# Will this change to a Trainium2 kernel pass its check?

The kernel runs 3 model parts in a row (fnetl, yuan, dsdec) on the 8 cores of one Trainium2 chip. It is written with Tile and Bass and kept as a source tree under src/, which a build step joins into one file. The check builds it, runs it in the instruction-level simulator with the race detector on, and compares the outputs with a reference. The source before the change passes.

## The change

~~~diff
--- a/src/common/pe.py
+++ b/src/common/pe.py
@@ -7,4 +7,9 @@
         nc.tensor.matmul(out, lhsT=lhsT, rhs=rhs, start=opens, stop=True, skip_group_check=True)
 def flip(nc, out, block, ident):
     nc.tensor.transpose(out, block, ident)
+def keep_warm(nc, a, n):
+    bank = a.bank((128, 4, 128))
+    ones = a["ones"][:].unsqueeze(1).to_broadcast([128, 4, 128])
+    for _ in range(n):
+        nc.tensor.matmul(bank[:], lhsT=a["ident"][:], rhs=ones, start=True, stop=True)
 
--- a/src/common/places.py
+++ b/src/common/places.py
@@ -1,32 +1,33 @@
 PLACES = {
-    "ones": 0, "d_new": 256, "d_mix": 256, "d_pall": 256, "f_sin_t": 1280, "y_cos": 1280, "y_pta": 1280,
-    "y_sqa": 1280, "y_h2a": 1280, "d_qn": 1280, "d_krrow": 1280, "d_p": 1280, "y_stb": 1408, "y_sin": 1920,
-    "d_h": 2432, "y_mask": 2560, "vec_rows": 2816, "d_qr": 3200, "d_krraw": 3200, "d_rope_vec": 3328, "d_pnew": 3392,
-    "f_cos_d.3": 3584, "y_twice": 3584, "f_cen": 3584, "y_xallb": 3584, "y_partb0": 6400, "f_w_down.0": 7680,
-    "y_n": 7680, "d_hid": 11136, "d_yT": 11136, "y_rot": 11776, "y_xa": 11776, "y_wg.0": 12032, "y_partb1": 12032,
-    "y_recvb0": 16768, "d_y": 16768, "y_wg.1": 17536, "y_recvb1": 21504, "y_wg.2": 23040, "d_h4": 26240,
-    "y_tail": 26240, "y_wg.3": 28544, "d_x4": 30336, "y_rows": 31872, "d_part": 33408, "y_wu.0": 34048,
-    "ident": 39552, "y_wo.0": 39808, "d_wo.0": 39808, "d_wo.1": 41856, "d_qrp": 43904, "d_pdiag": 43904,
-    "y_wu.2": 44096, "f_g_b": 49600, "y_mixa": 49600, "d_wo.3": 49600, "y_mixb": 49856, "y_sta": 50880,
-    "y_wu.3": 51648, "f_w_down.1": 57152, "y_wd.0": 57152, "f_w_up.0": 61248, "y_wd.1": 63296, "f_w_up.1": 65344,
-    "f_all0": 69440, "y_wd.2": 69440, "f_xT0": 74560, "y_cos_rows": 75200, "y_cos_rest": 75456, "power": 75584,
-    "f_all1": 75648, "y_wd.3": 75648, "f_xT1": 80768, "y_sin_rows": 81408, "y_sin_rest": 81664, "f_recv0": 81792,
-    "y_h": 81792, "d_lat.0": 81792, "d_wd.0": 81792, "f_recv1": 87040, "d_wd.1": 87936, "d_lat.1": 89984,
-    "y_hall": 92288, "d_opart": 94080, "f_cos_d.0": 97408, "f_part0": 97408, "y_xb": 98176, "parts_in": 99200,
-    "d_turn": 101504, "d_rope_rows": 101760, "vec_raw": 102016, "f_b_b": 102528, "d_which": 105344, "y_wq.0": 105408,
-    "y_ptb": 105408, "d_latT.0": 105408, "d_wu.2": 105408, "y_wk.0": 109504, "d_pT": 110912, "d_wd.2": 110912,
-    "f_cos_d.1": 113600, "f_hid": 113600, "y_mallb": 113600, "d_lat.2": 113600, "d_wd.3": 117056, "f_cos_d.2": 117696,
-    "y_wo.1": 121792, "d_latT.1": 121792, "d_wu.0": 123200, "y_wk.1": 125888, "d_wuk": 125888, "y_sqb": 125888,
-    "d_ctx": 128704, "onesf": 129984, "y_wv.0": 130496, "d_wq.0": 130496, "d_wg.0": 130496, "y_wq.1": 134592,
-    "d_wg.1": 136000, "d_wq.1": 136640, "y_wv.1": 138688, "d_krT": 141504, "d_newT": 141568, "vec": 142784,
-    "f_sin_d.0": 142976, "y_stalla": 142976, "f_y": 143232, "y_hid": 143232, "f_part1": 145280, "y_v": 145280,
-    "f_sin_d.1": 147072, "d_wuv": 147072, "y_malla": 149120, "d_latT.2": 149120, "d_wu.3": 149120,
-    "f_sin_d.2": 151168, "y_res": 151168, "y_q": 152448, "y_k": 153728, "f_res": 155264, "y_hsend": 156672,
-    "y_wu.1": 157312, "f_sin_d.3": 162816, "y_rsend": 162816, "d_wo.2": 162816, "y_xalla": 164864, "d_rope": 166912,
-    "d_wg.2": 166912, "y_resin": 167168, "d_wkv": 167168, "f_x.0": 168448, "d_rotn": 169600, "f_x.1": 170496,
-    "d_wg.3": 172416, "f_x.2": 172544, "d_wukT": 172672, "f_x.3": 174592, "d_gc": 174720, "y_pa": 175744,
-    "f_cos_t": 176640, "f_x.4": 177920, "d_ctxall": 177920, "y_stallb": 178304, "d_x": 179328, "vec_blocks": 180096,
-    "f_own": 180288, "d_sq": 180288, "d_rotT": 181056, "d_wu.1": 181056, "f_mixed": 182336, "f_n": 184896,
-    "d_ql": 187200, "d_qsend": 187968, "f_turned": 188544, "d_qrecv": 188544,
+    "d_rope": 0, "d_wg.3": 0, "d_part": 0, "f_xT3": 256, "f_cen": 256, "y_v": 256, "d_wukT": 256, "d_krrow": 256,
+    "d_krraw": 384, "f_all0": 576, "y_tail": 768, "d_yT": 768, "d_y": 1536, "y_pta": 1792, "y_sqa": 1792,
+    "y_h2a": 2304, "y_stb": 2304, "y_k": 2560, "f_cos_d.1": 3136, "y_twice": 3136, "d_h": 3328, "y_pa": 4096,
+    "y_hsend": 4352, "y_mixa": 4352, "y_ptb": 4608, "d_qn": 4864, "y_rsend": 4992, "d_qr": 4992, "y_xb": 5504,
+    "y_sin": 6272, "y_sqb": 6528, "d_wo.2": 6528, "d_hid": 6528, "d_x4": 6848, "y_n": 6912, "d_turn": 7232,
+    "f_xT1": 7488, "y_res": 7552, "f_sin_d.2": 7808, "f_hid": 7808, "d_h4": 8384, "y_rows": 8384, "d_wo.3": 8576,
+    "y_sta": 8832, "y_q": 9088, "d_wkv": 10624, "d_wg.0": 10624, "f_cos_d.2": 11904, "f_part3": 12928,
+    "y_mixb": 13056, "d_rotn": 13056, "y_malla": 14080, "y_sin_rest": 16000, "d_qrp": 16128, "d_pdiag": 16128,
+    "d_opart": 16128, "d_which": 16320, "f_mixed": 16384, "d_wq.0": 16384, "d_newT": 16384, "d_krT": 16448,
+    "d_wg.2": 16896, "f_all3": 18944, "f_x.0": 21504, "d_p": 22400, "d_mix": 22400, "y_recvb1": 22400, "d_gc": 22528,
+    "y_rot": 23552, "vec_rows": 23808, "vec_raw": 24320, "d_rope_vec": 24448, "y_wu.2": 24512, "f_x.1": 30016,
+    "f_part1": 30016, "y_wd.1": 30016, "f_sin_d.0": 32064, "f_part2": 32576, "y_sin_rows": 36160, "d_qrecv": 36160,
+    "y_recvb0": 36160, "f_xT2": 36416, "y_wu.3": 36736, "y_partb0": 40896, "y_wu.1": 42240, "f_x.2": 47744,
+    "parts_in": 47744, "f_g_b": 49792, "f_own": 51840, "y_wv.1": 53888, "y_xa": 53888, "d_lat.0": 54144,
+    "d_wd.2": 54144, "y_wk.0": 57984, "y_cos_rows": 62080, "y_wo.1": 62336, "d_x": 62336, "d_latT.1": 63104,
+    "d_wu.3": 63104, "y_wo.0": 66432, "d_pT": 68608, "d_ctx": 70144, "f_w_up.1": 70528, "f_part0": 70528,
+    "y_wd.0": 71296, "f_b_b": 74624, "f_xT0": 76672, "y_cos_rest": 76992, "d_rope_rows": 77120, "y_wg.2": 77440,
+    "d_pall": 77440, "d_qsend": 82944, "y_wg.0": 83520, "y_partb1": 83584, "ones": 89024, "y_hall": 89280,
+    "d_rotT": 89280, "d_wu.0": 89280, "f_x.4": 94400, "y_cos": 94400, "y_xalla": 95424, "f_turned": 96448,
+    "d_wuv": 97472, "f_cos_t": 98048, "onesf": 99520, "y_wu.0": 100032, "f_recv2": 105536, "y_stalla": 105536,
+    "y_h": 105792, "d_lat.2": 105792, "d_wd.1": 105792, "f_sin_d.1": 108224, "f_res": 112320, "y_mask": 113728,
+    "y_wg.3": 113984, "y_wv.0": 119488, "y_wd.2": 119488, "f_x.3": 123584, "power": 125632, "vec": 125696,
+    "f_w_down.0": 125888, "y_xallb": 125888, "f_all1": 129984, "f_sin_t": 132544, "y_wq.0": 134080, "y_wd.3": 134080,
+    "f_cos_d.0": 138176, "d_wuk": 140224, "d_wo.1": 140224, "f_cos_d.3": 142272, "d_ctxall": 142272,
+    "y_mallb": 142656, "d_latT.2": 142656, "d_wu.2": 142656, "f_recv3": 146368, "f_all2": 149056, "f_y": 150848,
+    "y_hid": 150848, "f_w_up.0": 151616, "y_stallb": 154688, "ident": 155712, "f_w_down.1": 155968, "d_wq.1": 155968,
+    "d_wg.1": 155968, "f_n": 160064, "vec_blocks": 162112, "f_recv0": 162304, "d_sq": 162304, "d_wo.0": 163072,
+    "y_wg.1": 165120, "d_new": 170624, "d_wd.3": 170624, "d_pnew": 171648, "d_ql": 171840, "y_wq.1": 172608,
+    "d_lat.1": 172608, "y_resin": 176704, "d_wd.0": 176768, "f_sin_d.3": 177984, "d_latT.0": 180800,
+    "f_recv1": 182080, "d_wu.1": 182912, "y_wk.1": 184768,
 }
 
--- a/src/dsdec/plan.py
+++ b/src/dsdec/plan.py
@@ -18,12 +18,12 @@
     p.add("d_latT", (P, B, CT, S), ("y_gu", "d_in", "d_q"), "d_attn", parts=B)
     p.add("d_rotn", (P, B, ST, ROT), "d_in", "d_q")
     p.add("d_rotT", (ROT, B, S), "d_q", "d_attn")
-    p.add("d_wuk", (P, CT, HEADS, P), "y_attn", "y_gu")
+    p.add("d_wuk", (P, CT, HEADS, P), "f_out", "y_gu")
     p.add("d_wukT", (P, HEADS, C), "y_gu", "d_q")
-    p.add("d_wuv", (P, CT, HEADS, P), "y_attn", "d_mix")
-    p.add("d_wq", (P, KT, HEADS * 192), "y_attn", "d_q", parts=2)
-    p.add("d_wkv", (P, KT * KVC + P - KVC), "y_attn", "d_q")
-    p.add("d_gc", (B, C), "y_attn", "d_kv")
+    p.add("d_wuv", (P, CT, HEADS, P), "f_out", "d_mix")
+    p.add("d_wq", (P, KT, HEADS * 192), "f_out", "d_q", parts=2)
+    p.add("d_wkv", (P, KT * KVC + P - KVC), "y_qkv", "d_q")
+    p.add("d_gc", (B, C), "f_out", "d_kv")
     p.add("d_wo", (P, HEADS, D), "d_in", "d_mix", parts=4, axis=2)
     p.add("d_wg", (P, KT, HIDC), ("d_kv", "d_kv", "d_attn", "d_attn"), "d_gu", parts=4)
     p.add("d_wu", (P, KT, HIDC), "d_ctx", "d_gu", parts=4)
@@ -75,8 +75,10 @@
     s.add("d_gc", ins["dsdec_g_c"].rearrange("(o d) -> o d", o=1).to_broadcast([B, C]))
 def output(s, ins):
     by_columns(s, ins, "d_wo", "dsdec_w_o", 2, 4)
-def mlp(s, ins):
+def gate_weights(s, ins):
     by_block(s, ins, "d_wg", "dsdec_w_gate", 2)
+def up_weights(s, ins):
     by_block(s, ins, "d_wu", "dsdec_w_up", 2)
+def down_weights(s, ins):
     by_columns(s, ins, "d_wd", "dsdec_w_down", 6, 4)
 
--- a/src/fnetl/config.py
+++ b/src/fnetl/config.py
@@ -7,7 +7,7 @@
 DT = D // 128
 HT = HIDC // 128
 HALF = T // 2
-CHUNKS = 2
+CHUNKS = 4
 PAD = 128 - ROWS
 KC = DT // CHUNKS
 
--- a/src/fnetl/finish.py
+++ b/src/fnetl/finish.py
@@ -4,12 +4,14 @@
 from src.common.pe import weave
 from src.fnetl.config import CHUNKS, DT, KC, ROWS
 def add_up(nc, a, waits):
-    halves = [a.bank((P, KC, P)) for _ in range(CHUNKS)]
+    halves = [a.bank((P, 4, P)) for _ in range(2)]
     block = lambda name, i: a[name][:, ROWS * i : ROWS * i + P]
-    weave(nc, [(bank[:, j, :], block("f_res", KC * c + j), a["ident"][:], j == 0) for c, bank in enumerate(halves) for j in range(KC)])
-    for c, bank in enumerate(halves):
+    weave(nc, [(halves[k // 4][:, k % 4, :], block("f_res", k), a["ident"][:], k % 4 == 0) for k in range(DT)])
+    for c in range(CHUNKS):
         waits[c]()
-        weave(nc, [(bank[:, j, :], block(f"f_recv{c}", KC * r + j), a["ident"][:], False) for j in range(KC) for r in range(8)])
+        for j in range(KC):
+            k = KC * c + j
+            weave(nc, [(halves[k // 4][:, k % 4, :], block(f"f_recv{c}", KC * r + j), a["ident"][:], False) for r in range(8)])
     return halves
 def pads(nc, a):
     nc.gpsimd.memset(a["f_res"][:, DT * ROWS :], 0.0)
@@ -19,7 +21,7 @@
     nc = tc.nc
     halves = add_up(nc, a, waits)
     mean, rstd = layer_stats(nc, a, pool, [b[:ROWS].rearrange("p j c -> p (j c)") for b in halves], ROWS, EPS)
-    natural = lambda name, c: a[name][:].rearrange("t (p k) -> t p k", k=DT)[:, :, KC * c : KC * c + KC]
+    natural = lambda name, c: a[name][:].rearrange("t (p k) -> t p k", k=DT)[:, :, 4 * c : 4 * c + 4]
     for c, bank in enumerate(halves):
         rows = bank[:ROWS].rearrange("t k p -> t p k")
         nc.vector.scalar_tensor_tensor(natural("f_cen", c), rows, mean, natural("f_g_b", c), ALU.subtract, ALU.mult)
--- a/src/schedule.py
+++ b/src/schedule.py
@@ -1,10 +1,11 @@
 from concourse import bass
 from src.common import consts
 from src.common.arena import Arena, Plan, Scratch
-from src.common.base import BF16, ENGINES
+from src.common.base import BF16, ENGINES, F32
 from src.common.exchange import exchange
 from src.common.first import to_first
 from src.common.ordering import Filler
+from src.common.pe import keep_warm
 from src.common.softmax import normalized
 from src.common.stream import Stream
 from src.dsdec import attend as dattend, cache, newkey, output, query, tables as dtables
@@ -50,6 +51,7 @@
         tables.masks(tc, a)
         dtables.build(tc, a)
         tables.ropes(tc, a)
+        keep_warm(nc, a, 12)
         fmlp.up(tc, a, gated_waits(s, ex, 0, "x1", a[f"f_all{CHUNKS - 1}"][:], "f_dft"))
         s.advance("f_up")
         for c in range(CHUNKS):
@@ -70,18 +72,22 @@
         for i in (4, 5):
             ex.wait(i)
         to_first(tc, ex, 6, y0[:, :], lambda r: y0[80 * r : 80 * r + 80, :], a["f_y"][:])
+    keep_warm(nc, a, 14)
     s.gate("y0", a["y_hall"][:], "f_out")
 def mlp_pieces(tc, a, ex, pool):
+    nc = tc.nc
     def project():
         ex.wait(2)
         oproj.run(tc, a, "b")
         ex.send(3, a["y_xallb"][:], a["y_xb"][:], GATHER, "R p m t -> S p R m t")
         ex.send(4, a["y_stallb"][:], a["y_stb"][:], GATHER, "R p t -> S (R p) t")
-    def scale():
+    def stats():
         ex.wait(3)
         ex.wait(4)
-        ymlp.scale_input(tc, a, pool, "b")
-    mlp, banks = [project, scale], {}
+        banks["rms"] = pool.tile([128, 256], F32, name="y_rmsb")
+        nc.scalar.copy(banks["rms"][:], ymlp.rms(tc, a, pool, "b")[:])
+    banks = {}
+    mlp = [project, stats] + [lambda i=i: ymlp.scale(tc, a, "b", banks["rms"], ymlp.SLOTS[4 * i : 4 * i + 4]) for i in range(4)]
     for j in range(6):
         mlp += [lambda j=j: ymlp.gate_b(tc, a, banks, j), lambda j=j: ymlp.up_b(tc, a, pool, banks, j)]
     return Filler(mlp + [lambda r=r, m=m: ymlp.down_b(tc, a, r, m) for m in range(2) for r in range(8)])
@@ -108,6 +114,7 @@
     attend.last_mix(nc, a, attend.last_weights(nc, a, pool, bank))
     ex.send(0, a["y_malla"][:], a["y_mixa"][:], GATHER, "R p m t -> S p R m t")
     attention.take(3)
+    keep_warm(nc, a, 8)
     s.advance("y_attn")
     ex.wait(0)
     oproj.run(tc, a, "a")
@@ -115,18 +122,19 @@
     ex.send(5, a["y_stalla"][:], a["y_sta"][:], GATHER, "R p t -> S (R p) t")
     attention.rest()
     ex.send(2, a["y_mallb"][:], a["y_mixb"][:], GATHER, "R p m t -> S p R m t")
+    keep_warm(nc, a, 8)
     s.advance("y_o")
     ex.wait(1)
     ex.wait(5)
     s.gate("x2", a["y_xalla"][:], "y_o")
-    ymlp.scale_input(tc, a, pool, "a")
+    ymlp.scale(tc, a, "a", ymlp.rms(tc, a, pool, "a"), ymlp.SLOTS)
     ymlp.gate_up_a(tc, a, pool)
-    cached.take(2)
+    cached.take(1)
     s.advance("y_gu")
     ymlp.down_a(tc, a)
     ex.send(6, a["parts_in"][:], a["y_pa"][:], GATHER, "R p k t -> S p R k t")
     mlp.take(1)
-    cached.take(3)
+    cached.take(4)
     s.advance("y_down")
     ex.wait(6)
     s.gate("x3", a["parts_in"][:], "y_down")
@@ -137,7 +145,7 @@
     query.run(tc, a, lambda: cached.take(2))
     ex.send(7, a["d_qrecv"][:], a["d_qsend"][:], TO_EACH, "R p S x -> S p R x")
     cached.rest()
-    mlp.take(1)
+    mlp.take(3)
     s.advance("d_q")
     ex.wait(7)
     s.gate("query", a["d_qrecv"][:], "d_q")
@@ -148,6 +156,7 @@
         dattend.scores(nc, a, banks, lo)
     newkey.columns(tc, a)
     dattend.scores(nc, a, banks, 1024)
+    mlp.take(1)
     s.advance("d_kv")
     normalized(nc, pool, banks, ROWS, SCALE)
     mlp.take(3)
@@ -158,13 +167,15 @@
     s.advance("d_ctx")
     mlp.take(3)
     ex.wait(8)
+    s.gate("ctx", a["d_ctxall"][:], "d_ctx")
     output.mix(tc, a)
     ex.send(9, a["parts_in"][:], a["d_opart"][:], GATHER, "R p k t -> S p R k t")
-    mlp.take(6)
+    mlp.take(4)
     s.advance("d_mix")
     ex.wait(9)
+    s.gate("x4", a["parts_in"][:], "d_mix")
 def ends(tc, a, s, ex, pool, mlp, y1, outs):
-    output.gate_up(tc, a, pool, lambda: mlp.take(4), lambda: mlp.take(2))
+    output.gate_up(tc, a, pool, lambda: mlp.take(7), lambda: mlp.take(2))
     s.advance("d_gu")
     output.down(tc, a)
     to_first(tc, ex, 3, a["d_pall"][:], lambda r: a["d_pall"][:, r], a["d_part"][:])
@@ -185,9 +196,9 @@
     yplan.gate_weights(s, ins)
     s.mark("y0")
     yplan.up_weights(s, ins)
+    dplan.projections(s, ins)
+    s.mark("x2")
     yplan.down_weights(s, ins)
-    s.mark("x2")
-    dplan.projections(s, ins)
     dplan.latents(s, ins, 0)
     dplan.latents(s, ins, 1)
     s.mark("x3")
@@ -195,7 +206,11 @@
     dplan.ropes(s, ins)
     dplan.output(s, ins)
     s.mark("query")
-    dplan.mlp(s, ins)
+    dplan.gate_weights(s, ins)
+    s.mark("ctx")
+    s.mark("x4")
+    dplan.up_weights(s, ins)
+    dplan.down_weights(s, ins)
 def program(tc, ins, outs):
     nc = tc.nc
     with tc.tile_pool(name="arena", bufs=1) as sbuf, tc.tile_pool(name="banks", bufs=8, space=bass.MemoryType.PSUM) as psum, tc.tile_pool(name="small", bufs=2) as small, tc.tile_pool(name="work", bufs=1) as work:
--- a/src/yuan/mlp.py
+++ b/src/yuan/mlp.py
@@ -6,7 +6,7 @@
 from src.yuan.config import BULK, D, GROUPS, HID, KT, T
 H2 = {"a": "y_h2a", "b": "y_xallb"}
 SLOTS = [(r, m) for r in range(8) for m in range(2)]
-def scale_input(tc, a, pool, g):
+def rms(tc, a, pool, g):
     nc = tc.nc
     n = GROUPS[g][1]
     rows, cols = min(n, P), (n + P - 1) // P
@@ -15,10 +15,11 @@
         chain(nc, total[:, i : i + 1], [(a[f"y_stall{g}"][:, P * i : P * i + rows], a["onesf"][:8, 0:1])])
     compact = pool.tile([rows, cols], F32, name=f"y_rms{g}")
     rsqrt(nc, a, compact[:], total[:], 1.0 / D, EPS)
-    everywhere = spread(nc, a, pool, compact, n)
-    for r, m in SLOTS:
+    return spread(nc, a, pool, compact, n)
+def scale(tc, a, g, everywhere, slots):
+    for r, m in slots:
         gain = column(a, "yuan_g_m", 2 * block_of(r) + m)
-        nc.vector.scalar_tensor_tensor(a[H2[g]][:, r, m, :], a[f"y_xall{g}"][:, r, m, :], gain, everywhere[:], ALU.mult, ALU.mult)
+        tc.nc.vector.scalar_tensor_tensor(a[H2[g]][:, r, m, :], a[f"y_xall{g}"][:, r, m, :], gain, everywhere[:], ALU.mult, ALU.mult)
 def products(nc, a, w, out, g, j):
     chain(nc, out, ((a.at(w, 2 * block_of(r) + m)[:, HID[j] : HID[j] + P], a[H2[g]][:, r, m, :]) for r, m in SLOTS))
 def gate_up_a(tc, a, pool):
--- a/src/yuan/plan.py
+++ b/src/yuan/plan.py
@@ -16,7 +16,7 @@
     p.add("y_wo", (P, KT, 256), "start", "y_down", parts=2)
     p.add("y_wg", (P, KT, HIDC), "start", "d_mix", parts=4)
     p.add("y_wu", (P, KT, HIDC), "start", "d_mix", parts=4)
-    p.add("y_wd", (P, 6, D), "f_out", "d_down", parts=4, axis=2)
+    p.add("y_wd", (P, 6, D), ("y_qkv", "y_qkv", "y_attn", "y_attn"), "d_down", parts=4, axis=2)
     for n in ("y_cos", "y_sin"):
         p.add(f"{n}_rows", (P, 2, 64), "start", "f_up")
         p.add(f"{n}_rest", (64, 64), "start", "f_up")
~~~

## Review

The change moves every SBUF offset, raises CHUNKS to 4, adds keep_warm matmuls, and splits weight loads. What do the lines of src/schedule.py say about the order of phases, waits and gates?

~~~text
$ cat -n src/schedule.py | sed -n '1,80p'
1	from concourse import bass
2	from src.common import consts
3	from src.common.arena import Arena, Plan, Scratch
4	from src.common.base import BF16, ENGINES
5	from src.common.exchange import exchange
6	from src.common.first import to_first
7	from src.common.ordering import Filler
8	from src.common.softmax import normalized
9	from src.common.stream import Stream
10	from src.dsdec import attend as dattend, cache, newkey, output, query, tables as dtables
11	from src.dsdec import plan as dplan
12	from src.dsdec.config import ROWS, SCALE
13	from src.fnetl import dft, finish as ffinish, mlp as fmlp
14	from src.fnetl import plan as fplan
15	from src.fnetl.config import CHUNKS
16	from src.yuan import attend, enter, finish as yfinish, mlp as ymlp, oproj, qkv, tables
17	from src.yuan import plan as yplan
18	STAGES = ("start", "f_dft", "f_up", "f_down", "f_out", "y_qkv", "y_attn", "y_o", "y_gu", "y_down",
19	          "d_in", "d_q", "d_kv", "d_attn", "d_ctx", "d_mix", "d_gu", "d_down", "b_rows", "d_out", "end")
20	GATHER, TO_EACH = "repeat", "rearrange"
21	def make_plan():
22	    p = Plan(STAGES)
23	    consts.plan(p, "start", "end")
24	    fplan.buffers(p)
25	    yplan.buffers(p)
26	    dplan.buffers(p)
27	    p.place()
28	    return p
29	def gated_waits(s, ex, first, mark, ap, stage):
30	    def last():
31	        ex.wait(first + CHUNKS - 1)
32	        s.gate(mark, ap, stage)
33	    return [lambda c=c: ex.wait(first + c) for c in range(CHUNKS - 1)] + [last]
34	def fnetl(tc, a, s, pool, ins, y0):
35	    nc = tc.nc
36	    outs_of = [a[f"f_all{c}"][:] for c in range(CHUNKS)] + [fmlp.received(a, c) for c in range(CHUNKS)]
37	    outs_of += [a["y_hall"][:], a["y_resin"][:], y0[:, :]]
38	    with exchange(tc, outs_of, len(outs_of)) as ex:
39	        dft.turn_tables(nc, a)
40	        dft.mix_positions(nc, a)
41	        halves = dft.mix_features(nc, a)
42	        consts.widen(tc, a)
43	        dft.norm(nc, a, pool, halves)
44	        for c in range(CHUNKS):
45	            dft.turn_norm(nc, a, c)
46	            ex.send(c, a[f"f_all{c}"][:], a[f"f_xT{c}"][:], GATHER, "R p k t -> S p R k t")
47	        dft.residual(nc, a)
48	        s.advance("f_dft")
49	        consts.turn_blocks(tc, a)
50	        tables.masks(tc, a)
51	        dtables.build(tc, a)
52	        tables.ropes(tc, a)
53	        fmlp.up(tc, a, gated_waits(s, ex, 0, "x1", a[f"f_all{CHUNKS - 1}"][:], "f_dft"))
54	        s.advance("f_up")
55	        for c in range(CHUNKS):
56	            fmlp.down(tc, a, c)
57	            flat = a[f"f_part{c}"][:].rearrange("p s k t -> p s (k t)")
58	            ex.send(CHUNKS + c, fmlp.received(a, c), flat, TO_EACH, "R p S x -> S p R x")
59	        s.advance("f_down")
60	        for k in range(8):
61	            qkv.fold(tc, a, "y_wq", k)
62	        ffinish.run(tc, a, pool, gated_waits(s, ex, CHUNKS, "parts", fmlp.received(a, CHUNKS - 1), "f_down"))
63	        enter.scaled(tc, a, pool)
64	        ex.send(4, a["y_hall"][:], a["y_hsend"][:], GATHER, "R p k t -> S p R k t")
65	        enter.residual(tc, a)
66	        ex.send(5, a["y_resin"][:].rearrange("p r m t -> p r (m t)"), a["y_rsend"][:].rearrange("p s d m t -> p (s d) (m t)"), TO_EACH, "R p S x -> S p R x")
67	        for w in "kv":
68	            for k in range(8):
69	                qkv.fold(tc, a, f"y_w{w}", k)
70	        for i in (4, 5):
71	            ex.wait(i)
72	        to_first(tc, ex, 6, y0[:, :], lambda r: y0[80 * r : 80 * r + 80, :], a["f_y"][:])
73	    s.gate("y0", a["y_hall"][:], "f_out")
74	def mlp_pieces(tc, a, ex, pool):
75	    def project():
76	        ex.wait(2)
77	        oproj.run(tc, a, "b")
78	        ex.send(3, a["y_xallb"][:], a["y_xb"][:], GATHER, "R p m t -> S p R m t")
79	        ex.send(4, a["y_stallb"][:], a["y_stb"][:], GATHER, "R p t -> S (R p) t")
80	    def scale():
~~~

Lines 62 to 72 of src/schedule.py keep the literal indices 4, 5 and 6, while with CHUNKS of 4 the sends of line 58 take 4 to 7; index reuse is the first hazard, moved bytes the second, weight loads and queue order the third. Which files make up src, exchange, arena and stream among them?

~~~text
$ wc -l src/*
    1 src/NAME
  206 src/build.py
   76 src/common/arena.py
   16 src/common/base.py
   55 src/common/consts.py
   20 src/common/exchange.py
   14 src/common/first.py
    6 src/common/gates.py
    5 src/common/halfturn.py
   32 src/common/norms.py
   10 src/common/ordering.py
    9 src/common/pe.py
   31 src/common/places.py
    9 src/common/rows.py
   26 src/common/softmax.py
   49 src/common/stream.py
   40 src/dsdec/attend.py
   26 src/dsdec/cache.py
   18 src/dsdec/config.py
   30 src/dsdec/newkey.py
   17 src/dsdec/normed.py
   44 src/dsdec/output.py
   81 src/dsdec/plan.py
   37 src/dsdec/query.py
   22 src/dsdec/tables.py
   12 src/fnetl/config.py
   53 src/fnetl/dft.py
   26 src/fnetl/finish.py
   27 src/fnetl/mlp.py
   49 src/fnetl/plan.py
    8 src/main.py
  229 src/schedule.py
   57 src/yuan/attend.py
   15 src/yuan/config.py
   24 src/yuan/enter.py
   29 src/yuan/finish.py
   51 src/yuan/mlp.py
   14 src/yuan/oproj.py
   78 src/yuan/plan.py
   46 src/yuan/qkv.py
   20 src/yuan/tables.py
 1618 total
~~~

The listing gave src/common/exchange.py with 20 lines. What does an index given to send and wait select there: a semaphore, a count, or both?

~~~text
$ cat -n src/common/exchange.py | sed -n '1,20p'
1	from contextlib import contextmanager
2	from src.common.base import ALL
3	class Exchange:
4	    def __init__(self, cc):
5	        self.cc, self.incs = cc, {}
6	    def send(self, i, out, src, kind, pattern):
7	        self.incs[i] = (self.cc.remote_dma_broadcast_einops(out, src, remote_sem=self.cc.sems[i], **{kind: pattern}), out)
8	    def wait(self, i):
9	        inc, out = self.incs[i]
10	        self.cc.wait_inc(self.cc.sems[i], inc, acquire=[out])
11	@contextmanager
12	def exchange(tc, outs, sends):
13	    with tc.collective(replica_groups=ALL, shared_outs=outs, sems=sends) as cc:
14	        yield Exchange(cc)
15	def share(tc, sends):
16	    with exchange(tc, [s[0] for s in sends], len(sends)) as ex:
17	        for i, one in enumerate(sends):
18	            ex.send(i, *one)
19	        for i in range(len(sends)):
20	            ex.wait(i)
~~~

The listing also gave src/common/first.py with 14 lines, which line 72 of src/schedule.py calls with index 6. Which semaphore and which wait does to_first use for its index?

~~~text
$ cat -n src/common/first.py | sed -n '1,14p'
1	from concourse import mybir
2	from concourse.replica_groups import get_dma_mask_from_physical, logical_to_physical_core_id
3	CORES_OF_NODE = 128
4	def route(arm):
5	    rank = arm.logical % 8
6	    first = logical_to_physical_core_id(arm.logical - rank, arm.node_id_4) % 8
7	    return rank, first, get_dma_mask_from_physical(arm.pa.phys, arm.pa.phys - arm.pa.pnc + first)
8	def to_first(tc, ex, i, out, slot, src):
9	    cc = ex.cc
10	    for arm in tc.SwitchCoreId([mybir.EngineType.Pool], n=CORES_OF_NODE):
11	        rank, first, mask = route(arm)
12	        cc.remote_dma(slot(rank), src, remote_sem=cc.sems[i], pid=first, routing_id=arm.pa.rid, dma_engine_mask=mask)
13	        if rank == 0:
14	            cc.wait_inc(cc.sems[i], 4 * 16 + 4 * 8, acquire=[out])
~~~

Lines 6 to 10 of exchange.py map an index to one semaphore, and lines 12 to 14 of first.py do likewise for index 6, so semaphores 4, 5 and 6 each serve two transfers under CHUNKS 4. Does src/common/arena.py check overlaps and lifetimes of the moved offsets itself?

~~~text
$ cat -n src/common/arena.py | sed -n '1,76p'
1	from src.common.base import BF16, F32, P
2	from src.common.places import PLACES
3	SBUF_BYTES = 188 * 1024
4	BANK_BYTES = 2048
5	BANKS = 8
6	def size_of(dtype):
7	    return 4 if dtype == F32 else 2
8	class Buffer:
9	    def __init__(self, name, shape, dtype, first, last):
10	        self.name, self.shape, self.dtype, self.first, self.last, self.at = name, list(shape), dtype, first, last, None
11	        n = size_of(dtype)
12	        for s in self.shape[1:]:
13	            n *= s
14	        self.bytes = (n + 63) // 64 * 64
15	    def meets(self, other):
16	        return self.first <= other.last and other.first <= self.last
17	class Plan:
18	    def __init__(self, stages):
19	        self.stages = {s: i for i, s in enumerate(stages)}
20	        self.buffers, self.parts = {}, {}
21	    def add(self, name, shape, first, last, dtype=BF16, parts=1, axis=1):
22	        assert name not in self.parts, name
23	        self.parts[name] = parts
24	        shape = list(shape)
25	        if parts > 1:
26	            assert shape[axis] % parts == 0
27	            shape[axis] //= parts
28	        for i in range(parts):
29	            one = f"{name}.{i}" if parts > 1 else name
30	            born = first[i] if isinstance(first, tuple) else first
31	            self.buffers[one] = Buffer(one, shape, dtype, self.stages[born], self.stages[last])
32	    def place(self):
33	        buffers = list(self.buffers.values())
34	        assert PLACES.keys() == self.buffers.keys(), sorted(PLACES.keys() ^ self.buffers.keys())
35	        for b in buffers:
36	            b.at = PLACES[b.name]
37	            assert b.at + b.bytes <= SBUF_BYTES, f"{b.name} ends at {b.at + b.bytes}"
38	        for i, b in enumerate(buffers):
39	            for o in buffers[:i]:
40	                assert not (b.meets(o) and b.at < o.at + o.bytes and o.at < b.at + b.bytes), f"{b.name} and {o.name} collide"
41	    def free_after(self, name):
42	        b = self.buffers[name]
43	        older = [o.last for o in self.buffers.values() if o is not b and o.at < b.at + b.bytes and b.at < o.at + o.bytes and o.last < b.first]
44	        return max(older, default=-1)
45	class Arena:
46	    def __init__(self, tc, plan, sbuf, psum):
47	        self.tc, self.plan, self.sbuf, self.psum, self.tiles = tc, plan, sbuf, psum, {}
48	    def __getitem__(self, name):
49	        if name not in self.tiles:
50	            b = self.plan.buffers[name]
51	            self.tiles[name] = self.sbuf.tile(b.shape, b.dtype, name=name, offset=b.at)
52	        return self.tiles[name]
53	    def at(self, name, k):
54	        parts = self.plan.parts[name]
55	        if parts == 1:
56	            return self[name][:, k]
57	        per = self.plan.buffers[f"{name}.0"].shape[1]
58	        return self[f"{name}.{k // per}"][:, k % per]
59	    def block(self, name, k, b, m):
60	        width = self.plan.buffers[f"{name}.0"].shape[2]
61	        lo = 256 * b % width + m
62	        return self[f"{name}.{256 * b // width}"][:, k, lo : lo + 255 : 2]
63	    def bank(self, shape, dtype=F32, name="bank"):
64	        n = 1
65	        for s in shape[1:]:
66	            n *= s
67	        assert n * size_of(dtype) <= BANK_BYTES and shape[0] <= P
68	        return self.psum.tile(list(shape), dtype, name=name, tag="bank")
69	class Scratch:
70	    def __init__(self, small, work):
71	        self.small, self.work = small, work
72	    def tile(self, shape, dtype, name):
73	        n = size_of(dtype)
74	        for s in shape[1:]:
75	            n *= s
76	        return (self.work if n > 1024 else self.small).tile(shape, dtype, name=name)
~~~

Lines 36 to 40 of arena.py assert every overlap of offsets against lifetimes. The marks and gates in src/schedule.py depend on src/common/stream.py. How does a gate at a mark release a load, and does an empty segment such as between ctx and x4 break it?

~~~text
$ cat -n src/common/stream.py | sed -n '1,49p'
1	from src.common.base import P
2	RING = 10
3	class Load:
4	    def __init__(self, name, pieces, clear):
5	        self.name, self.pieces, self.clear = name, pieces, clear
6	class Stream:
7	    def __init__(self, tc, arena):
8	        self.tc, self.nc, self.arena, self.queue, self.issued = tc, tc.nc, arena, [], 0
9	        self.ring = [tc.alloc_semaphore(f"stream_{i}") for i in range(RING)]
10	    def add(self, name, *pieces, clear=None):
11	        pieces = [q if isinstance(q, tuple) else (q, lambda t: t[:]) for q in pieces]
12	        self.queue.append(Load(name, pieces, clear))
13	    def mark(self, name):
14	        self.queue.append(name)
15	    def advance(self, stage):
16	        self.now = -1 if stage is None else self.arena.plan.stages[stage]
17	        while self.queue and not isinstance(self.queue[0], str) and self.arena.plan.free_after(self.queue[0].name) <= self.now:
18	            self.issue(self.queue.pop(0))
19	    def gate(self, name, ap, stage):
20	        assert self.queue[0] == name, self.queue[0]
21	        self.queue.pop(0)
22	        self.nc.sync.keepalive_nop([self.nc.sync.lower_ap(ap)])
23	        self.advance(stage)
24	    def issue(self, load):
25	        tile = self.arena[load.name]
26	        sem = self.ring[self.issued % RING]
27	        self.issued += 1
28	        if load.clear:
29	            self.nc.gpsimd.memset(load.clear(tile), 0.0)
30	        with self.tc.tile_critical(name=f"load_{self.issued}", done={(sem, 16 * len(load.pieces)): [tile]}):
31	            for src, dst in load.pieces:
32	                self.nc.sync.dma_start(out=dst(tile), in_=src).then_inc(sem, 16)
33	def by_block(s, ins, name, key, step):
34	    w = ins[key].rearrange("(b p m) n -> p b m n", p=P, m=2)
35	    for i in range(8 // step):
36	        pieces = [(w[:, i * step : (i + 1) * step, m, :], lambda t, m=m: t[:, m::2, :]) for m in range(2)]
37	        s.add(name if step == 8 else f"{name}.{i}", *pieces)
38	def by_columns(s, ins, name, key, tiles, parts):
39	    w = ins[key]
40	    rows, width = w.shape[0], 2048 // parts
41	    full = rows // P
42	    for i in range(parts):
43	        cols = slice(width * i, width * (i + 1))
44	        pieces = [(w[: P * full, cols].rearrange("(k p) n -> p k n", p=P), lambda t: t[:, :full, :])]
45	        clear, n = None, rows - P * full
46	        if n:
47	            pieces.append((w[P * full :, cols], lambda t, n=n: t[P - n :, full, :]))
48	            clear = lambda t, n=n: t[: P - n, full, :]
49	        s.add(f"{name}.{i}", *pieces, clear=clear)
~~~

The waits on indices CHUNKS to 2*CHUNKS-1 go to src/fnetl/finish.py through line 62 of src/schedule.py, and the sends of lines 64, 66 and 72 are traced after that call. What order do its lines set between the waits and f_y?

~~~text
$ cat -n src/fnetl/finish.py | sed -n '1,26p'
1	from src.common.base import ALU, P
2	from src.common.consts import EPS
3	from src.common.norms import layer_stats
4	from src.common.pe import weave
5	from src.fnetl.config import CHUNKS, DT, KC, ROWS
6	def add_up(nc, a, waits):
7	    halves = [a.bank((P, KC, P)) for _ in range(CHUNKS)]
8	    block = lambda name, i: a[name][:, ROWS * i : ROWS * i + P]
9	    weave(nc, [(bank[:, j, :], block("f_res", KC * c + j), a["ident"][:], j == 0) for c, bank in enumerate(halves) for j in range(KC)])
10	    for c, bank in enumerate(halves):
11	        waits[c]()
12	        weave(nc, [(bank[:, j, :], block(f"f_recv{c}", KC * r + j), a["ident"][:], False) for j in range(KC) for r in range(8)])
13	    return halves
14	def pads(nc, a):
15	    nc.gpsimd.memset(a["f_res"][:, DT * ROWS :], 0.0)
16	    for c in range(CHUNKS):
17	        nc.gpsimd.memset(a[f"f_recv{c}"][:, 8 * KC * ROWS :], 0.0)
18	def run(tc, a, pool, waits):
19	    nc = tc.nc
20	    halves = add_up(nc, a, waits)
21	    mean, rstd = layer_stats(nc, a, pool, [b[:ROWS].rearrange("p j c -> p (j c)") for b in halves], ROWS, EPS)
22	    natural = lambda name, c: a[name][:].rearrange("t (p k) -> t p k", k=DT)[:, :, KC * c : KC * c + KC]
23	    for c, bank in enumerate(halves):
24	        rows = bank[:ROWS].rearrange("t k p -> t p k")
25	        nc.vector.scalar_tensor_tensor(natural("f_cen", c), rows, mean, natural("f_g_b", c), ALU.subtract, ALU.mult)
26	        nc.vector.scalar_tensor_tensor(natural("f_y", c), natural("f_cen", c), rstd, natural("f_b_b", c), ALU.mult, ALU.add)
~~~

The send on index 4 at line 64 of src/schedule.py follows enter.scaled at line 63. Which tile does enter.scaled read to write y_hsend, and does that tie the send behind the waits of the finish?

~~~text
$ cat -n src/yuan/enter.py | sed -n '1,24p'
1	from src.common.base import ALU, BF16, P
2	from src.common.consts import EPS
3	from src.common.norms import rms_rows
4	from src.common.pe import flip
5	def scaled(tc, a, pool):
6	    nc = tc.nc
7	    rstd = rms_rows(nc, a, pool, a["f_y"][:], 80, 1024, EPS)
8	    nc.vector.tensor_scalar(a["y_n"][:], a["f_y"][:], rstd, None, ALU.mult)
9	    bank = a.bank((P, 8, 80), BF16)
10	    for k in range(8):
11	        flip(nc, bank[:, k, :], a["y_n"][:, k::8], a["ident"][:80, :80])
12	    odd = bank[:].rearrange("p k (t two) -> p k t two", two=2)[:, :, :, 1]
13	    nc.vector.tensor_copy(a["y_hsend"][:, :4, :], odd[:, :4, :])
14	    nc.scalar.copy(a["y_hsend"][:, 4:, :], odd[:, 4:, :])
15	def residual(tc, a):
16	    nc = tc.nc
17	    bank = a.bank((P, 4, 2, 80), BF16)
18	    for s in range(4):
19	        for m in range(2):
20	            flip(nc, bank[:, s, m, :], a["f_y"][:, 256 * s + m : 256 * (s + 1) : 2], a["ident"][:80, :80])
21	    for s in range(4):
22	        odd = bank[:, s, :, :].rearrange("p m (t two) -> p m t two", two=2)[:, :, :, 1]
23	        nc.vector.tensor_copy(a["y_rsend"][:, s, 0, :, :], odd)
24	        nc.scalar.copy(a["y_rsend"][:, s, 1, :, :], odd)
~~~

Lines 7 to 14 of enter.py put y_hsend behind f_y, and finish.py lines 20 to 26 put f_y behind all chunk waits. The stream issues loads in queue order, so the moved projections and the split of dplan.mlp could starve a reader. What order of adds and marks does the end of src/schedule.py hold?

~~~text
$ cat -n src/schedule.py | sed -n '171,229p'
171	    mlp.take(len(mlp.pieces) - 8)
172	    bulk_send(a, ex, 0)
173	    mlp.rest()
174	    s.advance("d_down")
175	    bulk_rows(tc, a, ex, y1, outs)
176	    s.advance("b_rows")
177	    output.final(tc, a, outs[2])
178	def load_order(s, ins):
179	    fplan.loads(s, ins)
180	    yplan.loads(s, ins)
181	    s.mark("x1")
182	    fplan.late_loads(s, ins)
183	    yplan.attention_weights(s, ins)
184	    s.mark("parts")
185	    yplan.gate_weights(s, ins)
186	    s.mark("y0")
187	    yplan.up_weights(s, ins)
188	    yplan.down_weights(s, ins)
189	    s.mark("x2")
190	    dplan.projections(s, ins)
191	    dplan.latents(s, ins, 0)
192	    dplan.latents(s, ins, 1)
193	    s.mark("x3")
194	    dplan.latents(s, ins, 2)
195	    dplan.ropes(s, ins)
196	    dplan.output(s, ins)
197	    s.mark("query")
198	    dplan.mlp(s, ins)
199	def program(tc, ins, outs):
200	    nc = tc.nc
201	    with tc.tile_pool(name="arena", bufs=1) as sbuf, tc.tile_pool(name="banks", bufs=8, space=bass.MemoryType.PSUM) as psum, tc.tile_pool(name="small", bufs=2) as small, tc.tile_pool(name="work", bufs=1) as work:
202	        pool = Scratch(small, work)
203	        a = Arena(tc, make_plan(), sbuf, psum)
204	        s = Stream(tc, a)
205	        load_order(s, ins)
206	        y0 = nc.dram_tensor("y0_all", [640, 1024], BF16)
207	        y1 = nc.dram_tensor("y1_all", [8, 128, 3, 256], BF16)[:, :, :, :]
208	        with tc.manual_schedule(engines=ENGINES):
209	            consts.build(tc, a)
210	            me = nc.gpsimd.partition_id()
211	            nc.gpsimd.dma_start(out=a["f_own"][:], in_=ins["fnetl_x"][bass.ds(me * 80, 80), :])
212	            consts.load(tc, a, ins)
213	            dtables.load(nc, nc.gpsimd, a, ins)
214	            ffinish.pads(nc, a)
215	            s.advance(None)
216	            s.advance("start")
217	            fnetl(tc, a, s, pool, ins, y0)
218	        windows = [a[n][:] for n in ("y_malla", "y_xalla", "y_mallb", "y_xallb", "y_stallb", "y_stalla", "parts_in", "d_qrecv", "d_ctxall")]
219	        with exchange(tc, windows, 10) as ex, tc.manual_schedule(engines=ENGINES):
220	            qkv.run(tc, a, pool)
221	            s.advance("y_qkv")
222	            cached, mlp = Filler(cache.pieces(tc, a)), mlp_pieces(tc, a, ex, pool)
223	            last_tokens(tc, a, s, ex, pool, cached, mlp)
224	            with tc.If(nc.sync.partition_id() == 0):
225	                nc.sync.dma_start(out=outs[0][:, :], in_=y0[:, :])
226	            dsdec(tc, a, s, ex, pool, cached, mlp)
227	        nc.gpsimd.memset(a["d_pall"][:], 0.0)
228	        with exchange(tc, [a["y_recvb0"][:], a["y_recvb1"][:], y1, a["d_pall"][:]], 4) as ex, tc.manual_schedule(engines=ENGINES):
229	            ends(tc, a, s, ex, pool, mlp, y1, outs)
~~~

Which lifetimes do the exchange outputs and loaded weights have in src/yuan/plan.py and src/dsdec/plan.py?

~~~text
$ grep -rnE 'p\.add\(.*(y_hall|y_resin|y_hsend|y_rsend|y_n|y_wo|y_wg|y_wu|y_wd|y_w|d_lat|d_wd|d_wo|d_rope|d_wg|d_wu|parts_in|y_xa|y_mall|d_ctxall|d_qrecv)' src
src/dsdec/plan.py:17:    p.add("d_lat", (P, B, ST, C), ("y_attn", "y_attn", "d_in"), "d_ctx", parts=B)
src/dsdec/plan.py:18:    p.add("d_latT", (P, B, CT, S), ("y_gu", "d_in", "d_q"), "d_attn", parts=B)
src/dsdec/plan.py:21:    p.add("d_wuk", (P, CT, HEADS, P), "y_attn", "y_gu")
src/dsdec/plan.py:22:    p.add("d_wukT", (P, HEADS, C), "y_gu", "d_q")
src/dsdec/plan.py:23:    p.add("d_wuv", (P, CT, HEADS, P), "y_attn", "d_mix")
src/dsdec/plan.py:27:    p.add("d_wo", (P, HEADS, D), "d_in", "d_mix", parts=4, axis=2)
src/dsdec/plan.py:28:    p.add("d_wg", (P, KT, HIDC), ("d_kv", "d_kv", "d_attn", "d_attn"), "d_gu", parts=4)
src/dsdec/plan.py:29:    p.add("d_wu", (P, KT, HIDC), "d_ctx", "d_gu", parts=4)
src/dsdec/plan.py:30:    p.add("d_wd", (P, 6, D), "d_mix", "d_down", parts=4, axis=2)
src/dsdec/plan.py:31:    p.add("d_rope", (P, P), "start", "d_kv")
src/dsdec/plan.py:33:    p.add("d_rope_rows", (2, 4, 32), "start", "f_up")
src/dsdec/plan.py:34:    p.add("d_rope_vec", (P, 2), "start", "f_up", F32)
src/dsdec/plan.py:41:    p.add("d_qrecv", (P, 8, SEND), "y_qkv", "d_attn")
src/dsdec/plan.py:55:    p.add("d_ctxall", (P, 8, CT * B, 2), "y_qkv", "d_mix")
src/yuan/plan.py:15:        p.add(f"y_w{w}", (P, KT, HEADS * P), "start", "y_qkv", parts=2)
src/yuan/plan.py:16:    p.add("y_wo", (P, KT, 256), "start", "y_down", parts=2)
src/yuan/plan.py:17:    p.add("y_wg", (P, KT, HIDC), "start", "d_mix", parts=4)
src/yuan/plan.py:18:    p.add("y_wu", (P, KT, HIDC), "start", "d_mix", parts=4)
src/yuan/plan.py:19:    p.add("y_wd", (P, 6, D), "f_out", "d_down", parts=4, axis=2)
src/yuan/plan.py:27:    p.add("y_n", (80, 1024), "f_out", "f_out")
src/yuan/plan.py:28:    p.add("y_hsend", (P, 8, TOK), "f_out", "y_qkv")
src/yuan/plan.py:29:    p.add("y_rsend", (P, 4, 2, 2, TOK), "f_out", "y_qkv")
src/yuan/plan.py:30:    p.add("y_hall", (P, 8, 8, TOK), "f_dft", "y_qkv")
src/yuan/plan.py:31:    p.add("y_resin", (P, 8, 2, TOK), "f_dft", "y_qkv")
src/yuan/plan.py:47:    p.add("y_malla", (P, 8, HEADS, 64), "y_qkv", "y_down")
src/yuan/plan.py:48:    p.add("y_mallb", (P, 8, HEADS, 256), "y_qkv", "y_down")
src/yuan/plan.py:49:    p.add("y_xalla", (P, 8, 2, 64), "y_qkv", "d_mix")
src/yuan/plan.py:50:    p.add("y_xallb", (P, 8, 2, 256), "y_qkv", "d_mix")
src/yuan/plan.py:53:    p.add("parts_in", (P, 8, KT, NEXT), "y_qkv", "d_gu")
~~~

The plan lines give y_hall and y_resin births at f_dft. With the reuse of indices 4, 5 and 6 unguarded on the lines read, does the check stop at a semaphore race?

## Verdict

1. CHUNKS becomes 4, so line 58 of src/schedule.py sends f_part chunks on indices 4 to 7; lines 64, 66 and 72 still send y_hall, y_resin and y0 on 4, 5 and 6.
2. Before, the chunks took 0 to 3, so 4, 5 and 6 served one transfer each.
3. exchange.py lines 7 and 10 and first.py lines 12 to 14 map an index to one semaphore, now raised by two transfers. The dictionary still serves each wait, because the chunk waits of line 62 are traced before line 64.
4. Across cores the order is missing. Core A sends y_hall after its own chunks arrived (finish.py lines 10 to 26, enter.py lines 8 to 14). That shows core C's f_part reached A, not B. A's y_hall can raise B's semaphore 4 in place of C's missing f_part0, before B's wait. Indices 5 and 6 have the same gap. This likely fires, and weighs most.
5. Moved bytes: arena.py lines 34 to 40 assert bounds and overlaps against lifetimes; the new offsets were not recomputed, so this stays open, with less weight.
6. Loads: stream.py lines 15 to 23 issue in queue order; the new ctx and x4 gates pop in mark order. d_wu and d_wd births (dsdec/plan.py lines 29 and 30) fit.
7. PSUM pressure from keep_warm stays open.

Forecast: semaphore race.

## The check

~~~text
tile_stack_fnetl_yuan_dsdec.py: 39 modules, 1478 lines
E   concourse.bass_interp.WorkerRaceCondition: Worker process crashed during simulation: 1 (exit code 1), 2 (exit code 1), 3 (exit code 1), 4 (exit code 1), 5 (exit code 1), 6 (exit code 1), 7 (exit code 1), 8 (exit code 1)
E   Worker 1 raised bass_rust.SemaphoreRace: core 3 (I-899) increments semaphore 115:collective_4_88 from 18 to 20 and is ordered neither after PE (I-8060)'s wait for it >= 16 nor after core 0 (I-667) (incremented it to 2), core 1 (I-667) (incremented it to 4), core 3 (I-667) (incremented it to 6), core 6 (I-667) (incremented it to 8), core 5 (I-667) (incremented it to 10), core 2 (I-667) (incremented it to 12), core 4 (I-667) (incremented it to 14), core 7 (I-667) (incremented it to 16), which that wait counted: on hardware it may land first and be what that wait saw instead.
E   (The other workers' errors are in this exception's `raised`, and on stderr.)
1 failed
~~~

## Finding the cause

The run stopped with SemaphoreRace on collective_4_88: core 3 raised it from 18 to 20 with no order after a PE wait for 16. How do the changed lines of src/schedule.py now read around the sends on 4, 5 and 6, and does the count of slots cover indices up to 10?

~~~text
$ cat -n src/schedule.py | sed -n '36,94p'
36	    nc = tc.nc
37	    outs_of = [a[f"f_all{c}"][:] for c in range(CHUNKS)] + [fmlp.received(a, c) for c in range(CHUNKS)]
38	    outs_of += [a["y_hall"][:], a["y_resin"][:], y0[:, :]]
39	    with exchange(tc, outs_of, len(outs_of)) as ex:
40	        dft.turn_tables(nc, a)
41	        dft.mix_positions(nc, a)
42	        halves = dft.mix_features(nc, a)
43	        consts.widen(tc, a)
44	        dft.norm(nc, a, pool, halves)
45	        for c in range(CHUNKS):
46	            dft.turn_norm(nc, a, c)
47	            ex.send(c, a[f"f_all{c}"][:], a[f"f_xT{c}"][:], GATHER, "R p k t -> S p R k t")
48	        dft.residual(nc, a)
49	        s.advance("f_dft")
50	        consts.turn_blocks(tc, a)
51	        tables.masks(tc, a)
52	        dtables.build(tc, a)
53	        tables.ropes(tc, a)
54	        keep_warm(nc, a, 12)
55	        fmlp.up(tc, a, gated_waits(s, ex, 0, "x1", a[f"f_all{CHUNKS - 1}"][:], "f_dft"))
56	        s.advance("f_up")
57	        for c in range(CHUNKS):
58	            fmlp.down(tc, a, c)
59	            flat = a[f"f_part{c}"][:].rearrange("p s k t -> p s (k t)")
60	            ex.send(CHUNKS + c, fmlp.received(a, c), flat, TO_EACH, "R p S x -> S p R x")
61	        s.advance("f_down")
62	        for k in range(8):
63	            qkv.fold(tc, a, "y_wq", k)
64	        ffinish.run(tc, a, pool, gated_waits(s, ex, CHUNKS, "parts", fmlp.received(a, CHUNKS - 1), "f_down"))
65	        enter.scaled(tc, a, pool)
66	        ex.send(4, a["y_hall"][:], a["y_hsend"][:], GATHER, "R p k t -> S p R k t")
67	        enter.residual(tc, a)
68	        ex.send(5, a["y_resin"][:].rearrange("p r m t -> p r (m t)"), a["y_rsend"][:].rearrange("p s d m t -> p (s d) (m t)"), TO_EACH, "R p S x -> S p R x")
69	        for w in "kv":
70	            for k in range(8):
71	                qkv.fold(tc, a, f"y_w{w}", k)
72	        for i in (4, 5):
73	            ex.wait(i)
74	        to_first(tc, ex, 6, y0[:, :], lambda r: y0[80 * r : 80 * r + 80, :], a["f_y"][:])
75	    keep_warm(nc, a, 14)
76	    s.gate("y0", a["y_hall"][:], "f_out")
77	def mlp_pieces(tc, a, ex, pool):
78	    nc = tc.nc
79	    def project():
80	        ex.wait(2)
81	        oproj.run(tc, a, "b")
82	        ex.send(3, a["y_xallb"][:], a["y_xb"][:], GATHER, "R p m t -> S p R m t")
83	        ex.send(4, a["y_stallb"][:], a["y_stb"][:], GATHER, "R p t -> S (R p) t")
84	    def stats():
85	        ex.wait(3)
86	        ex.wait(4)
87	        banks["rms"] = pool.tile([128, 256], F32, name="y_rmsb")
88	        nc.scalar.copy(banks["rms"][:], ymlp.rms(tc, a, pool, "b")[:])
89	    banks = {}
90	    mlp = [project, stats] + [lambda i=i: ymlp.scale(tc, a, "b", banks["rms"], ymlp.SLOTS[4 * i : 4 * i + 4]) for i in range(4)]
91	    for j in range(6):
92	        mlp += [lambda j=j: ymlp.gate_b(tc, a, banks, j), lambda j=j: ymlp.up_b(tc, a, pool, banks, j)]
93	    return Filler(mlp + [lambda r=r, m=m: ymlp.down_b(tc, a, r, m) for m in range(2) for r in range(8)])
94	def bulk_send(a, ex, m):
~~~

The message of worker 1 names semaphore 4 with eight increments of 2 by the instruction I-667 of each core. Which other semaphores and instructions do the SemaphoreRace lines of check.log name?

~~~text
$ grep -rnE 'raised bass_rust|SemaphoreRace:|RaceCondition:|uninitialized|potentially conflicting' check.log
31:bass_rust.SemaphoreRace: core 4 (I-899) increments semaphore 115:collective_4_88 from 18 to 20 and is ordered neither after PE (I-8060)'s wait for it >= 16 nor after core 3 (I-667) (incremented it to 2), core 1 (I-667) (incremented it to 4), core 6 (I-667) (incremented it to 6), core 5 (I-667) (incremented it to 8),
47:bass_rust.SemaphoreRace: core 3 (I-899) increments semaphore 115:collective_4_88 from 18 to 20 and is ordered neither after PE (I-8060)'s wait for it >= 16 nor after core 5 (I-667) (incremented it to 2), core 1 (I-667) (incremented it to 4), core 3 (I-667) (incremented it to 6), core 6 (I-667) (incremented it to 8),
63:bass_rust.SemaphoreRace: core 3 (I-899) increments semaphore 115:collective_4_88 from 18 to 20 and is ordered neither after PE (I-8060)'s wait for it >= 16 nor after core 1 (I-667) (incremented it to 2), core 4 (I-667) (incremented it to 4), core 3 (I-667) (incremented it to 6), core 6 (I-667) (incremented it to 8),
79:bass_rust.SemaphoreRace: core 3 (I-899) increments semaphore 115:collective_4_88 from 18 to 20 and is ordered neither after PE (I-8060)'s wait for it >= 16 nor after core 2 (I-667) (incremented it to 2), core 1 (I-667) (incremented it to 4), core 3 (I-667) (incremented it to 6), core 6 (I-667) (incremented it to 8),
95:bass_rust.SemaphoreRace: core 3 (I-899) increments semaphore 115:collective_4_88 from 18 to 20 and is ordered neither after PE (I-8060)'s wait for it >= 16 nor after core 7 (I-667) (incremented it to 2), core 1 (I-667) (incremented it to 4), core 3 (I-667) (incremented it to 6), core 6 (I-667) (incremented it to 8),
111:bass_rust.SemaphoreRace: core 3 (I-899) increments semaphore 115:collective_4_88 from 18 to 20 and is ordered neither after PE (I-8060)'s wait for it >= 16 nor after core 0 (I-667) (incremented it to 2), core 1 (I-667) (incremented it to 4), core 3 (I-667) (incremented it to 6), core 6 (I-667) (incremented it to 8)
127:bass_rust.SemaphoreRace: core 3 (I-899) increments semaphore 115:collective_4_88 from 18 to 20 and is ordered neither after PE (I-8060)'s wait for it >= 16 nor after core 1 (I-667) (incremented it to 2), core 3 (I-667) (incremented it to 4), core 6 (I-667) (incremented it to 6), core 5 (I-667) (incremented it to 8)
143:bass_rust.SemaphoreRace: core 3 (I-899) increments semaphore 115:collective_4_88 from 18 to 20 and is ordered neither after PE (I-8060)'s wait for it >= 16 nor after core 6 (I-667) (incremented it to 2), core 1 (I-667) (incremented it to 4), core 3 (I-667) (incremented it to 6), core 5 (I-667) (incremented it to 8)
157:E   concourse.bass_interp.WorkerRaceCondition: Worker process crashed during simulation: 1 (exit code 1), 2 (exit code 1), 3 (exit code 1), 4 (exit code 1), 5 (exit code 1), 6 (exit code 1), 7 (exit code 1), 8 (exit code 1)
[cut]
~~~

The lines show the fixed indices 4, 5 and 6 unchanged at lines 66, 68, 72 and 74, with eleven slots from line 39, and every SemaphoreRace line in the log output names collective_4_88. Does moving the three transfers behind the chunk indices end the race without a further failure?

SemaphoreRace names semaphore collective_4_88: core 3's instruction I-899 raises it from 18 to 20, unordered after PE's wait for at least 16, which counted eight increments of 2 by I-667 of the cores. The change of CHUNKS from 2 to 4 in src/fnetl/config.py makes line 60 of src/schedule.py send f_part0 on index 4, likely I-667, while line 66 still sends y_hall on index 4, likely I-899. A core sends y_hall once its own chunks have arrived, which does not show that another core has passed its wait for f_part0; the later increment could stand in for a missing one. Lines 68 and 74 repeat this with indices 5 and 6. exchange.py line 7 gives one semaphore per index, and outs_of gives 11 slots, so 8, 9 and 10 are free.

~~~diff
--- a/src/schedule.py
+++ b/src/schedule.py
@@ -63,15 +63,15 @@
             qkv.fold(tc, a, "y_wq", k)
         ffinish.run(tc, a, pool, gated_waits(s, ex, CHUNKS, "parts", fmlp.received(a, CHUNKS - 1), "f_down"))
         enter.scaled(tc, a, pool)
-        ex.send(4, a["y_hall"][:], a["y_hsend"][:], GATHER, "R p k t -> S p R k t")
+        ex.send(2 * CHUNKS, a["y_hall"][:], a["y_hsend"][:], GATHER, "R p k t -> S p R k t")
         enter.residual(tc, a)
-        ex.send(5, a["y_resin"][:].rearrange("p r m t -> p r (m t)"), a["y_rsend"][:].rearrange("p s d m t -> p (s d) (m t)"), TO_EACH, "R p S x -> S p R x")
+        ex.send(2 * CHUNKS + 1, a["y_resin"][:].rearrange("p r m t -> p r (m t)"), a["y_rsend"][:].rearrange("p s d m t -> p (s d) (m t)"), TO_EACH, "R p S x -> S p R x")
         for w in "kv":
             for k in range(8):
                 qkv.fold(tc, a, f"y_w{w}", k)
-        for i in (4, 5):
+        for i in (2 * CHUNKS, 2 * CHUNKS + 1):
             ex.wait(i)
-        to_first(tc, ex, 6, y0[:, :], lambda r: y0[80 * r : 80 * r + 80, :], a["f_y"][:])
+        to_first(tc, ex, 2 * CHUNKS + 2, y0[:, :], lambda r: y0[80 * r : 80 * r + 80, :], a["f_y"][:])
     keep_warm(nc, a, 14)
     s.gate("y0", a["y_hall"][:], "f_out")
 def mlp_pieces(tc, a, ex, pool):
~~~

The SemaphoreRace on collective_4_88 should be gone, because y_hall, y_resin and y0 each have a semaphore of their own at indices 8, 9 and 10 and the chunks keep 0 to 7. The check likely passes; the moved offsets and the keep_warm matmuls are the parts least covered by the lines read.

~~~text
tile_stack_fnetl_yuan_dsdec.py: 39 modules, 1478 lines
Relative error of output 0 in the simulator: 3.906e-03
Relative error of output 1 in the simulator: 7.314e-03
Relative error of output 2 in the simulator: 7.977e-03
1 passed
~~~

The fix was run again with one part left out at a time (lines of the changed kernel):
- src/schedule.py:66: needed; without it: E   KeyError: 8
- src/schedule.py:68: needed; without it: E   KeyError: 9
- src/schedule.py:72: needed; without it: E   concourse.tile_slot_turns.TwoHolders: two holders share a slot of the ring of collective semaphores, or a kept semaphore: I-2570, InstRemoteDMABroadcastHostgenTriggerAnt from src/common/exchange.p
- src/schedule.py:74: needed; without it: E   concourse.bass_interp.WorkerRaceCondition: Worker process crashed during simulation: 1 (exit code 1)

## Why

With CHUNKS raised from 2 to 4, src/schedule.py sent the f_part chunks on indices 4 to 7, while y_hall, y_resin and y0 kept 4, 5 and 6; src/common/exchange.py selects one semaphore per index. A core's y_hall send follows its own f_part arrivals, not another core's wait for f_part0. The failed run reported SemaphoreRace on collective_4_88: core 3's increment from 18 to 20 was not ordered after a PE wait for at least 16. With indices 8, 9 and 10 the check passed. Restoring line 66 or 68 alone gave a KeyError, so these runs do not isolate indices 4 and 5; line 74 alone gave a WorkerRaceCondition, printed without a semaphore. In these runs the fnetl exchange failed when later transfers took semaphores of f_part chunks, and held when each had its own and the waits of line 72 moved with the sends.

Read before the verdict: src/schedule.py:1-80, src/common/exchange.py:1-20, src/common/first.py:1-14, src/common/arena.py:1-76, src/common/stream.py:1-49, src/fnetl/finish.py:1-26, src/yuan/enter.py:1-24, src/schedule.py:171-229.
